# Will this change to a Trainium2 kernel pass its check?

The kernel runs 3 model parts in a row (f5, fnetb, gmlpl) on the 8 cores of one Trainium2 chip. It is written with Tile and Bass and kept as a source tree under src/, which a build step joins into one file. The check builds it, runs it in the instruction-level simulator with the race detector on, and compares the outputs with a reference. The source before the change passes.

## The change

~~~diff
--- a/src/common/consts.py
+++ b/src/common/consts.py
@@ -6,7 +6,7 @@
     Slot("c.zero", (128, 512), BF16, "start", "end"),
     Slot("c.turn", (128, 128), BF16, "start", "f5.qkv"),
     Slot("c.eps", (128, 2), F32, "start", "end"),
-    Slot("c.half", (2, 128), BF16, "start", "fb.down0"),
+    Slot("c.half", (2, 128), BF16, "start", "fb.mix1"),
     Slot("c.avg", (128, 128), F32, "start", "end"),
     Slot("c.dif", (128, 128), F32, "start", "end"),
 ]
--- a/src/common/pe.py
+++ b/src/common/pe.py
@@ -4,6 +4,9 @@
     for i, (lhs, rhs) in enumerate(pairs):
         done = k.nc.tensor.matmul(out, lhsT=lhs, rhs=rhs, start=start and i == 0, stop=stop and i == last)
     return done
+def seed(k, out, rows):
+    for i, x in enumerate(rows):
+        k.nc.tensor.matmul(out, lhsT=k["c.idb"][:], rhs=x, start=i == 0, stop=False)
 def transpose(k, out, in_):
     n = in_.shape[0]
     return k.nc.tensor.transpose(out, in_, k["c.idb"][:n, :n])
--- a/src/f5/hand.py
+++ b/src/f5/hand.py
@@ -1,10 +1,11 @@
 def store_next(k):
     k.exchange.store([(k.outs[0].rearrange("(j p) c -> p j c", p=128)[:, 2:6, 0:768], k["fb.x0"][:])])
-def send(k):
-    y, side, low = k["f5.y"], k["f5.side"], k["f5.low"]
-    parts = [(lambda r, j=j: side[16 * r : 16 * r + 16, j, :], y[16 * j : 16 * j + 16, 768:1024]) for j in range(4)]
-    parts += [(lambda r, j=j: low[16 * r : 16 * r + 16, j, :], y[64 + 16 * j : 80 + 16 * j, :]) for j in range(2)]
-    k.exchange.to_root([side[:], low[:]], parts)
+def send_side(k):
+    y, side = k["f5.y"], k["f5.side"]
+    k.exchange.to_root([side[:]], [(lambda r, j=j: side[16 * r : 16 * r + 16, j, :], y[16 * j : 16 * j + 16, 768:1024]) for j in range(4)])
+def send_low(k):
+    y, low = k["f5.y"], k["f5.low"]
+    k.exchange.to_root([low[:]], [(lambda r, j=j: low[16 * r : 16 * r + 16, j, :], y[64 + 16 * j : 80 + 16 * j, :]) for j in range(2)])
 def store(k):
     out = k.outs[0].rearrange("(j p) c -> p j c", p=128)
     k.exchange.store([(out[:, 2:6, 768:1024], k["f5.side"][:]), (out[:, 0:2, :], k["f5.low"][:])])
--- a/src/fnetb/ffn.py
+++ b/src/fnetb/ffn.py
@@ -1,6 +1,6 @@
 from src.common import bias
-from src.common.ctx import ACT, ALU
-from src.common.pe import accumulate, transpose
+from src.common.ctx import ACT
+from src.common.pe import accumulate, seed, transpose
 from src.fnetb.config import HALF, KD, KH, OWN, W_DOWN, W_UP
 CUTS = ((0, 8), (8, KH))
 def enter(k):
@@ -19,11 +19,11 @@
 def bend(k, hid, bank, cut):
     src = bank[:, 0, : OWN * (cut[1] - cut[0])].rearrange("p (m t) -> p m t", t=OWN)
     return k.tables.activate(hid[:, slice(*cut), :], src, ACT.Gelu_apprx_tanh)
-def down(k, n, hid, bank, tiles, last=KH - 1):
+def down(k, n, hid, bank, tiles, ours=False):
     for t in tiles:
         for h in range(2):
             done = k.nc.tensor.matmul(
-                bank[64 * h : 64 * h + 64, 0, :HALF], lhsT=hid[:, t, :], rhs=W_DOWN[n].view(k, t, HALF * h, HALF), start=t == 0, stop=t == last
+                bank[64 * h : 64 * h + 64, 0, :HALF], lhsT=hid[:, t, :], rhs=W_DOWN[n].view(k, t, HALF * h, HALF), start=t == 0 and not ours, stop=t == KH - 1 and not ours
             )
     return done
 def theirs(k, n):
@@ -40,7 +40,7 @@
             last = down(k, n, k["fb.hidU"], total, range(*cut))
         pipe.mark("pe", last)
     return total
-def run(k, n):
+def run(k, n, residual):
     for i, cut in enumerate(CUTS):
         bank = k.arena.bank("fb.hid", i)
         up(k, n, k["fb.x1T"], bank, cut)
@@ -50,7 +50,8 @@
         copy(out=give[:, cut], in_=total[:, 0, cut])
     k.exchange.to_partner([(k["fb.take"][:], give[:])])
     ours = k.arena.bank("fb.ours")
-    down(k, n, k["fb.hidT"], ours, range(KH), last=None)
+    seed(k, ours[:, 0, :HALF], [x[:] for x in residual])
+    down(k, n, k["fb.hidT"], ours, range(KH), ours=True)
     nc.tensor.matmul(ours[:, 0, :HALF], lhsT=k["c.idb"][:], rhs=k["fb.take"][:], start=False, stop=True)
-    nc.vector.tensor_tensor(out=k["fb.z"][:], in0=ours[:, 0, :HALF], in1=k["fb.res"][:], op=ALU.add)
+    return ours[:, 0, :HALF]
 
--- a/src/fnetb/hand.py
+++ b/src/fnetb/hand.py
@@ -5,7 +5,7 @@
         cut = slice(384 * h, 384 * h + 384)
         k.exchange.gather([(k["fb.x0"][:, :, cut], y[0:64, cut], BY_TOKEN)], i=16)
     for h in range(2):
-        k.nc.vector.tensor_copy(out=k["fb.own"][64 * h : 64 * h + 64, :], in_=y[0:64, 384 * h : 384 * h + 384])
+        k.nc.vector.tensor_copy(out=k["fb.first"][64 * h : 64 * h + 64, :], in_=y[0:64, 384 * h : 384 * h + 384])
 def again(k):
     for h in range(2):
         out = k["fb.x1"][:, :, 384 * h : 384 * h + 384]
--- a/src/fnetb/mix.py
+++ b/src/fnetb/mix.py
@@ -1,5 +1,4 @@
-from src.common.ctx import ALU
-from src.common.pe import accumulate, transpose
+from src.common.pe import accumulate, seed, transpose
 from src.fnetb.config import HALF, KD, W_COS, W_SIN
 def prepare(k):
     ps = k.arena.bank("fb.cst")[:, 0, :].rearrange("p (j c) -> p j c", c=128)
@@ -19,13 +18,15 @@
         for h in range(2):
             k.nc.tensor.matmul(
                 ps[64 * h : 64 * h + 64, :], lhsT=k["fb.ab"][:, c, 64 * s : 64 * s + 64], rhs=w.view(k, c, HALF * h, HALF),
-                start=c + s == 0, stop=c == KD - 1 and s == 1,
+                start=False, stop=c == KD - 1 and s == 1,
             )
-def run(k, n):
+def begin(k, own):
+    ps = k.arena.bank("fb.channels")[:, 0, :HALF]
+    seed(k, ps, [x[:] for x in own])
+    return ps
+def run(k, n, ps):
     for c in range(KD):
         tokens(k, n, c)
-    ps = k.arena.bank("fb.channels")[:, 0, :HALF]
     for c in range(KD):
         channels(k, ps, c)
-    return k.nc.vector.tensor_tensor(out=k["fb.z"][:], in0=ps, in1=k["fb.own"][:], op=ALU.add)
 
--- a/src/fnetb/norm.py
+++ b/src/fnetb/norm.py
@@ -1,26 +1,28 @@
 from src.common.ctx import ACT, ALU
 from src.common.norm import moments
 from src.common.pe import warm
-def run(k, name, out16, out32=None, shift=None):
-    nc, z, st = k.nc, k["fb.z"], k["fb.stat"]
-    moments(k, st[:, 6:8], st[:, 0:6].unsqueeze(1), [z[:]])
+def run(k, name, z, out16, out32=None, shift=None):
+    nc, st = k.nc, k["fb.stat"]
+    moments(k, st[:, 6:8], st[:, 0:6].unsqueeze(1), [z])
     ps = k.arena.bank("fb.moments")[:, 0, :]
     nc.tensor.matmul(ps[:, 0:2], lhsT=k["c.avg"][:], rhs=st[:, 6:8], start=True, stop=True)
     nc.tensor.matmul(ps[:, 2:3], lhsT=k["c.dif"][:], rhs=st[:, 6:7], start=True, stop=True)
     warm(k, 1.1, "fb.warm2")
-    nc.vector.tensor_copy(out=st[:, 9:11], in_=ps[:, 1:3])
-    nc.vector.scalar_tensor_tensor(
-        out=st[:, 11:12], in0=st[:, 10:11], scalar=st[:, 10:11], in1=st[:, 9:10], op0=ALU.mult, op1=ALU.add
-    )
-    k.tables.activate(st[:, 12:13], st[:, 11:12], ACT.Sqrt, bias=k["c.eps"][:, 0:1])
+    nc.scalar.activation(out=st[:, 11:12], in_=ps[:, 2:3], func=ACT.Square)
+    nc.vector.tensor_scalar(out=st[:, 10:11], in0=ps[:, 1:2], scalar1=k["c.eps"][:, 0:1], scalar2=None, op0=ALU.add)
+    k.tables.activate(st[:, 12:13], st[:, 11:12], ACT.Sqrt, bias=st[:, 10:11])
     if name[0] == "a":
         k.tables.swap(ACT.Gelu_apprx_tanh)
     xg = k["fb.xg"]
-    nc.vector.scalar_tensor_tensor(
-        out=xg[:], in0=z[:], scalar=ps[:, 0:1], in1=k[f"fb.g_{name}"][:], op0=ALU.subtract, op1=ALU.mult
-    )
+    nc.vector.scalar_tensor_tensor(out=xg[:], in0=z, scalar=ps[:, 0:1], in1=k[f"fb.g_{name}"][:], op0=ALU.subtract, op1=ALU.mult)
     nc.vector.reciprocal(out=st[:, 12:13], in_=st[:, 12:13])
     for out, add in ((out16, k[f"fb.b_{name}"][:]), (out32, shift)):
         if out is not None:
             nc.vector.scalar_tensor_tensor(out=out, in0=xg[:], scalar=st[:, 12:13], in1=add, op0=ALU.mult, op1=ALU.add)
+def split(k, name, x, high=None):
+    if high is None:
+        high = k[f"{name}h"]
+        k.nc.scalar.copy(out=high[:], in_=x[:])
+    k.nc.vector.tensor_tensor(out=k[f"{name}l"][:], in0=x[:], in1=high[:], op=ALU.subtract)
+    return high, k[f"{name}l"]
 
--- a/src/fnetb/plan.py
+++ b/src/fnetb/plan.py
@@ -5,16 +5,19 @@
     *W_SIN.slots("f5.attend", "fb.mix1"),
     Slot("fb.ct", (128, 512), BF16, "f5.attend", "f5.hand"),
     Slot("fb.cst", (128, 4, 128), BF16, "f5.down", "fb.mix1"),
-    Slot("fb.vec", (2, 10, HALF), BF16, "f5.attend", "fb.down0"),
+    Slot("fb.vec", (2, 10, HALF), BF16, "f5.attend", "fb.mix1"),
     *[Slot(f"fb.{v}_{n}", (128, HALF), BF16, "f5.proj", "fb.down1") for v in "gb" for n in NORMS],
     *W_UP[0].slots("f5.attend", "fb.up0"),
-    *W_DOWN[0].slots("f5.attend", "fb.down0", "f5.proj", (2, 3, 4, 5)),
-    *W_UP[1].slots("f5.proj", "fb.up1", "f5.up", (2,)),
+    *W_DOWN[0].slots("f5.proj", "fb.down0"),
+    *W_UP[1].slots("f5.proj", "fb.up1", "fb.mix0", (2,)),
     *W_DOWN[1].slots("fb.mix0", "fb.down1", "fb.mix1", (4, 5)),
     *[Slot(f"fb.x{n}", (128, 4, 768), BF16, first, last) for n, first, last in ((0, "f5.attend", "g.out"), (1, "f5.hand", "fb.mix1"))],
-    Slot("fb.own", (128, HALF), F32, "f5.hand", "fb.mix1"),
+    Slot("fb.first", (128, HALF), BF16, "f5.hand", "fb.mix0"),
+    Slot("fb.own", (128, HALF), F32, "fb.down0", "fb.mix1"),
+    Slot("fb.ownl", (128, HALF), BF16, "fb.down0", "fb.mix1"),
+    Slot("fb.resh", (128, HALF), BF16, "fb.mix0", "fb.down1"),
+    Slot("fb.resl", (128, HALF), BF16, "fb.mix0", "fb.down1"),
     Slot("fb.ab", (128, KD, 128), BF16, "fb.mix0", "fb.mix1"),
-    Slot("fb.z", (128, HALF), F32, "fb.mix0", "fb.down1"),
     Slot("fb.stat", (128, 16), F32, "fb.mix0", "fb.down1"),
     Slot("fb.xg", (128, HALF), F32, "fb.mix0", "fb.down1"),
     Slot("fb.xa", (128, HALF), BF16, "fb.mix0", "fb.down1"),
--- a/src/gmlpl/inner.py
+++ b/src/gmlpl/inner.py
@@ -57,17 +57,18 @@
         nc.vector.scalar_tensor_tensor(out=at, in0=k["g.total"][:], scalar=st[:, j, MEAN : MEAN + 1], in1=ps, op0=ALU.mult, op1=ALU.subtract)
         nc.vector.scalar_tensor_tensor(out=at, in0=at, scalar=st[:, j, NEG : NEG + 1], in1=k["g.rest"][:], op0=ALU.mult, op1=ALU.add)
         k.tables.activate(at, at, ACT.Gelu_apprx_tanh)
+    k.tables.swap(ACT.Sqrt)
     for j in range(2):
         nc.vector.bn_stats(out=k["g.bn"][:, j, :], in_=v[:, j, :])
     k.exchange.gather([(k["g.bns"][:], k["g.bn"][:], "R p j s -> S p j R s")])
-def other_half(k):
+def other_norm(k):
     nc, st = k.nc, k["g.stat"]
     for j in range(2):
         center(k, k["g.xn"][:, j, :], k["g.x"][:, j, :], st[:, j, MEAN : MEAN + 1], st[:, j, RS : RS + 1])
     flip(k, k["g.xn"], k["g.hT"], [nc.scalar.copy, nc.vector.tensor_copy, nc.scalar.copy])
+def other_half(k):
     for m in range(KC):
         ps = k.arena.bank("g.u", m)[:, 0, :256]
         accumulate(k, ps, [(k["g.wuf"][:, t, 128 * m : 128 * m + 128], k["g.hT"][:, t, :]) for t in range(KX)])
         k.tables.activate(k["g.uT"][:, m, :], ps, ACT.Gelu_apprx_tanh, bias=k["g.bu"][:, m : m + 1])
-    k.tables.swap(ACT.Sqrt)
 
--- a/src/gmlpl/outer.py
+++ b/src/gmlpl/outer.py
@@ -1,17 +1,18 @@
 import concourse.bass as bass
 from src.common import bias
-from src.common.ctx import ALU
+from src.common.ctx import ACT, ALU
 from src.common.norm import center, rstd
-from src.common.pe import accumulate, warm
+from src.common.pe import accumulate
 from src.gmlpl.config import KC, W_OUT, column
-def gate(k):
+def stats(k):
     nc, st = k.nc, k["g.stat"]
     for j in range(2):
         nc.vector.bn_aggr(out=st[:, j, 0:2], in_=k["g.bns"][:, j, :, :])
-    rstd(k, st[:, :, 2:3], st[:, :, 1:2], k["c.eps"][:, 1:2])
+    rstd(k, st[:, :, 2:3], st[:, :, 1:2], k["c.eps"][:, 1:2], ACT.Gelu_apprx_tanh)
     for j in range(2):
         center(k, k["g.vn"][:, j, :], k["g.v"][:, j, :], st[:, j, 0:1], st[:, j, 2:3])
-    warm(k, 1.2, "g.warm3")
+def gate(k):
+    nc = k.nc
     for m in range(KC):
         ps = k.arena.bank("g.side", m)[:, 0, :256]
         accumulate(k, ps, [(k["g.vn"][:, j, 128 * m : 128 * m + 128], k["g.wpT"][:, j, :]) for j in range(2)])
--- a/src/gmlpl/plan.py
+++ b/src/gmlpl/plan.py
@@ -1,16 +1,16 @@
 from src.common.arena import BF16, F32, Banks, Slot
 from src.gmlpl.config import CH, KC, KD, KX, N_ROWS, W_OUT, W_U, W_V
 SLOTS = [
-    *W_U.slots("fb.mix1", "fb.down1"),
-    *W_V.slots("fb.down0", "fb.mix1"),
+    *W_U.slots("fb.up1", "fb.down1"),
+    *W_V.slots("fb.mix0", "fb.mix1"),
     *W_OUT.slots("fb.down1", "g.out"),
-    Slot("g.rows", (32, 128), BF16, "f5.attend", "f5.hand"),
-    Slot("g.cols", (128, N_ROWS), F32, "f5.hand", "g.out"),
-    Slot("g.wp", (128, 2, 256), BF16, "f5.attend", "f5.hand"),
-    Slot("g.wpT", (128, 2, 256), BF16, "f5.hand", "g.out"),
-    Slot("g.ones", (128, 128), BF16, "f5.hand", "fb.mix1"),
-    Slot("g.pos", (128, 256), F32, "f5.hand", "f5.hand"),
-    Slot("g.add", (128, KC, 256), F32, "f5.hand", "g.out"),
+    Slot("g.rows", (32, 128), BF16, "f5.attend", "fb.mix1"),
+    Slot("g.cols", (128, N_ROWS), F32, "fb.mix1", "g.out"),
+    Slot("g.wp", (128, 2, 256), BF16, "f5.attend", "fb.mix1"),
+    Slot("g.wpT", (128, 2, 256), BF16, "fb.mix1", "g.out"),
+    Slot("g.ones", (128, 128), BF16, "fb.mix1", "fb.mix1"),
+    Slot("g.pos", (128, 256), F32, "fb.mix1", "fb.mix1"),
+    Slot("g.add", (128, KC, 256), F32, "fb.mix1", "g.out"),
     Slot("g.x", (128, 2, 768), BF16, "fb.down0", "g.out"),
     Slot("g.x8", (128, 2, 1024), BF16, "g.in", "g.out"),
     Slot("g.stat", (128, 2, 32), F32, "g.in", "g.out"),
@@ -39,14 +39,12 @@
 BANKS = {
     "g.wpT": Banks((6,), 1, BF16),
     "g.cols": Banks((7,)),
-    "g.add": Banks((0, 6)),
+    "g.add": Banks((0, 7)),
     "g.xT": Banks((0, 1, 2), 1, BF16),
     "g.warm": Banks((5,)),
     "g.rows": Banks((5, 6)),
     "g.v": Banks((3, 4)),
     "g.u": Banks((5, 6, 7)),
-    "g.warm2": Banks((4,)),
-    "g.warm3": Banks((7,)),
     "g.side": Banks((0, 1, 2)),
     "g.part": Banks((3, 4, 5, 6)),
     "g.sum": Banks((7,)),
--- a/src/schedule.py
+++ b/src/schedule.py
@@ -18,7 +18,7 @@
 ORDER += [f"fb.{stage}{n}" for n in range(2) for stage in ("mix", "up", "down")] + ["g.in", "g.out", "end"]
 SLOTS = consts.SLOTS + bias.SLOTS + stream.SLOTS + plan.SLOTS + fb_plan.SLOTS + g_plan.SLOTS
 BANKS = plan.BANKS | fb_plan.BANKS | g_plan.BANKS
-TAIL = ("fb.y1T", "fb.take", "g.x", "g.bns", "fb.out", "g.parts", "g.out")
+TAIL = ("fb.y1T", "f5.low", "fb.take", "g.x", "g.bns", "fb.out", "g.parts", "g.out")
 ENGINES = {getattr(mybir.EngineType, name) for name in ("PE", "Activation", "DVE", "Pool", "SP")}
 def run(k):
     with k.tc.sbuf_pool(name="arena", bufs=1) as sbuf, k.tc.psum_pool(name="banks", bufs=1) as psum:
@@ -45,11 +45,10 @@
     g_load.small(k)
     fb_load.fourier(k)
     fb_load.up(k, 0)
-    fb_load.down(k, 0, (0, 1))
     attend.run(k)
     k.stream.pause(k.exchange.last)
-    fb_load.down(k, 0, (2, 3, 4, 5))
-    fb_load.up(k, 1, (0, 1))
+    fb_load.down(k, 0)
+    fb_load.up(k, 1, (0,))
     k.exchange.ready(*(k[name][:] for name in ("f5.g2T", "f5.take", "fb.x0")), sends=5)
     position.mask(k)
     proj.gate(k, 0)
@@ -57,51 +56,58 @@
     proj.run(k)
     ffn.run(k)
     k.stream.pause(arrived=k["f5.g2T"][0:1, 0, 0:1])
-    fb_load.up(k, 1, (2,))
+    fb_load.up(k, 1, (1,))
     fb_hand.enter(k)
     k.stream.pause(arrived=k["fb.x0"][0:1, 0, 0:1])
-    k.exchange.ready(*(k[name][:] for name in ("fb.y1T", "fb.take", "f5.side", "f5.low", "fb.x1")), sends=5)
+    k.exchange.ready(*(k[name][:] for name in ("fb.y1T", "f5.side", "fb.take", "fb.x1")), sends=5)
     fb_mix.prepare(k)
-    fb_load.spread(k, 1)
-    position.prepare(k)
-    position.added(k)
+    warm(k, 3.2, "fb.warm")
 def fnetb(k):
+    own = [k["fb.first"]]
     for n in range(2):
-        fb_mix.run(k, n)
+        z = fb_mix.begin(k, own)
+        fb_mix.run(k, n, z)
         if n == 0:
-            fb_load.down(k, 1, (0, 1, 2, 3))
-            hand.store_next(k)
+            fb_load.up(k, 1, (2,))
+            fb_load.down(k, 1, (0, 1))
+            g_load.half(k, "v")
         else:
             fb_load.down(k, 1, (4, 5))
-            g_load.half(k, "u")
-        fb_norm.run(k, f"a{n}", k["fb.xa"][:], k["fb.res"][:], k["fb.bb"][:, n, :])
+            hand.store_next(k)
+        fb_norm.run(k, f"a{n}", z, k["fb.xa"][:], k["fb.res"][:], k["fb.bb"][:, n, :])
         fb_ffn.enter(k)
-        fb_ffn.run(k, n)
-        k.stream.pause(arrived=k["fb.take"][0:1, 0:1])
+        residual = fb_norm.split(k, "fb.res", k["fb.res"])
+        hand.send_low(k) if n else hand.send_side(k)
+        k.stream.pause(arrived=k["fb.y1T"][0:1, 0, 0:1])
+        g_load.half(k, "u") if n else fb_load.down(k, 1, (2, 3))
+        z = fb_ffn.run(k, n, residual)
         if n == 0:
-            g_load.half(k, "v")
-            hand.send(k)
-            fb_norm.run(k, "b0", k["fb.x2"][:], k["fb.own"][:], k["fb.b_b0"][:])
+            fb_norm.run(k, "b0", z, k["fb.x2"][:], k["fb.own"][:], k["fb.b_b0"][:])
             fb_hand.again(k)
+            own = fb_norm.split(k, "fb.own", k["fb.own"], k["fb.x2"])
             k.stream.pause(arrived=k["fb.x1"][0:1, 0, 0:1])
-            k.exchange.ready(*(k[name][:] for name in TAIL), sends=8)
+            k.exchange.ready(*(k[name][:] for name in TAIL), sends=9)
+            position.prepare(k)
+            fb_load.spread(k, 1)
             inner.prepare_v(k)
-            warm(k, 1.5, "fb.warm")
+            position.added(k)
         else:
-            hand.store(k)
-            fb_norm.run(k, "b1", k["fb.x2"][:])
+            fb_norm.run(k, "b1", z, k["fb.x2"][:])
             fb_hand.leave(k)
             k.stream.pause(arrived=k["g.x"][0:1, 0, 0:1])
             g_load.out(k)
             inner.prepare_u(k)
-            warm(k, 1.5, "g.warm")
+            warm(k, 2.0, "g.warm")
 def gmlpl(k):
     inner.gate_half(k)
     fb_hand.send(k)
     k.stream.pause(arrived=k["g.bns"][0:1, 0, 0, 0:1].bitcast(BF16))
     fb_hand.store(k)
+    hand.store(k)
+    inner.other_norm(k)
+    outer.residual(k)
+    outer.stats(k)
     inner.other_half(k)
-    outer.residual(k)
     outer.gate(k)
     outer.project(k)
     outer.finish(k)
~~~

## Review

The diff moves the calls of position.prepare and position.added into the n == 0 branch of fnetb, around inner.prepare_v; the slots g.cols and g.ones now begin at fb.mix1, and g.rows and g.wp now last until it. Starting from the schedule hunk, in which order does src/schedule.py call these before the change, and what are the stages?

~~~text
$ cat -n src/schedule.py | sed -n '1,80p'
1	from concourse import mybir
2	from src.common import bias, consts, pipeline, stream
3	from src.common.arena import BF16, Arena, BankRing
4	from src.common.exchange import Exchange
5	from src.common.pe import warm
6	from src.common.tables import Tables
7	from src.f5 import attend, ffn, front, hand, load, plan, proj, qkv
8	from src.fnetb import ffn as fb_ffn
9	from src.fnetb import hand as fb_hand
10	from src.fnetb import load as fb_load
11	from src.fnetb import mix as fb_mix
12	from src.fnetb import norm as fb_norm
13	from src.fnetb import plan as fb_plan
14	from src.gmlpl import inner, outer, position
15	from src.gmlpl import load as g_load
16	from src.gmlpl import plan as g_plan
17	ORDER = ["start", "f5.front", "f5.qkv", "f5.attend", "f5.proj", "f5.up", "f5.down", "f5.hand"]
18	ORDER += [f"fb.{stage}{n}" for n in range(2) for stage in ("mix", "up", "down")] + ["g.in", "g.out", "end"]
19	SLOTS = consts.SLOTS + bias.SLOTS + stream.SLOTS + plan.SLOTS + fb_plan.SLOTS + g_plan.SLOTS
20	BANKS = plan.BANKS | fb_plan.BANKS | g_plan.BANKS
21	TAIL = ("fb.y1T", "fb.take", "g.x", "g.bns", "fb.out", "g.parts", "g.out")
22	ENGINES = {getattr(mybir.EngineType, name) for name in ("PE", "Activation", "DVE", "Pool", "SP")}
23	def run(k):
24	    with k.tc.sbuf_pool(name="arena", bufs=1) as sbuf, k.tc.psum_pool(name="banks", bufs=1) as psum:
25	        k.arena = Arena(sbuf, psum, SLOTS, BANKS, ORDER)
26	        k.exchange, k.stream, k.tables, k.pipe = Exchange(k.tc), stream.Stream(k), Tables(k), pipeline.Pipeline(k)
27	        with k.tc.manual_schedule(engines=ENGINES):
28	            f5(k)
29	            fnetb(k)
30	            gmlpl(k)
31	def f5(k):
32	    consts.identity(k)
33	    load.first(k)
34	    k.exchange.ready(k["f5.modrows"][:])
35	    bias.clear(k)
36	    front.run(k)
37	    load.second(k)
38	    qkv.run(k, BankRing(k.arena, "f5.ring"))
39	    load.biases(k)
40	    load.small(k)
41	    fb_load.biases(k)
42	    g_load.biases(k)
43	    fb_load.rows(k)
44	    fb_load.vectors(k)
45	    g_load.small(k)
46	    fb_load.fourier(k)
47	    fb_load.up(k, 0)
48	    fb_load.down(k, 0, (0, 1))
49	    attend.run(k)
50	    k.stream.pause(k.exchange.last)
51	    fb_load.down(k, 0, (2, 3, 4, 5))
52	    fb_load.up(k, 1, (0, 1))
53	    k.exchange.ready(*(k[name][:] for name in ("f5.g2T", "f5.take", "fb.x0")), sends=5)
54	    position.mask(k)
55	    proj.gate(k, 0)
56	    fb_load.spread(k, 0)
57	    proj.run(k)
58	    ffn.run(k)
59	    k.stream.pause(arrived=k["f5.g2T"][0:1, 0, 0:1])
60	    fb_load.up(k, 1, (2,))
61	    fb_hand.enter(k)
62	    k.stream.pause(arrived=k["fb.x0"][0:1, 0, 0:1])
63	    k.exchange.ready(*(k[name][:] for name in ("fb.y1T", "fb.take", "f5.side", "f5.low", "fb.x1")), sends=5)
64	    fb_mix.prepare(k)
65	    fb_load.spread(k, 1)
66	    position.prepare(k)
67	    position.added(k)
68	def fnetb(k):
69	    for n in range(2):
70	        fb_mix.run(k, n)
71	        if n == 0:
72	            fb_load.down(k, 1, (0, 1, 2, 3))
73	            hand.store_next(k)
74	        else:
75	            fb_load.down(k, 1, (4, 5))
76	            g_load.half(k, "u")
77	        fb_norm.run(k, f"a{n}", k["fb.xa"][:], k["fb.res"][:], k["fb.bb"][:, n, :])
78	        fb_ffn.enter(k)
79	        fb_ffn.run(k, n)
80	        k.stream.pause(arrived=k["fb.take"][0:1, 0:1])
~~~

Lines 17 to 67 show the stages and that position.prepare and position.added ran before the loop; lifetimes are placed by Arena, not shown there. The diff changes the exchange calls, sends counts and ready lists, so how does src/common/exchange.py take sends and the ready lists?

~~~text
$ grep -rnE . src/common/exchange.py
1:import concourse.bass as bass
2:from concourse import mybir
3:from concourse.replica_groups import CoreAddress, get_dma_mask_from_physical, logical_to_physical_core_id
4:from src.common.ctx import CORES
5:from src.common.order import until
6:ALL = [list(range(CORES))]
7:ROOT = 0
8:def rank_of(arm):
9:    return arm.logical % CORES
10:def route(arm, rank):
11:    target = logical_to_physical_core_id(arm.logical - rank_of(arm) + rank, arm.node_id_4)
12:    at = CoreAddress.from_physical(target)
13:    return dict(pid=at.pnc, routing_id=at.rid, dma_engine_mask=get_dma_mask_from_physical(arm.pa.phys, target))
14:class Exchange:
15:    def __init__(self, tc):
16:        self.tc, self.block, self.cc, self.sent, self.last = tc, None, None, 0, None
17:    def ready(self, *outs, sends=1):
18:        self.block = self.tc.collective(replica_groups=ALL, shared_outs=list(outs), sems=sends)
19:        self.cc, self.sent = self.block.__enter__(), 0
20:    def _send(self, parts, how, sizes, behind=None):
21:        got, inc = self.cc.sems[self.sent], 0
22:        for out, mine, pattern in parts:
23:            inc += self.cc.remote_dma_broadcast_einops(out, mine, remote_sem=got, sizes=sizes, **{how: pattern})
24:            if behind is not None:
25:                until(self, self.cc.last_trigger.ins, behind)
26:        self.last = self.cc.last_trigger
27:        self.cc.wait_inc(got, inc, acquire=[out for out, _, _ in parts])
28:        self._next()
29:    def _next(self):
30:        self.sent += 1
31:        if self.sent == len(self.cc.sems):
32:            self.block.__exit__(None, None, None)
33:    def gather(self, parts, behind=None, **sizes):
34:        self._send(parts, "repeat", sizes, behind)
35:    def arms(self, *engines):
36:        for arm in self.tc.SwitchCoreId([getattr(mybir.EngineType, e) for e in engines], n=128):
37:            yield arm, rank_of(arm)
38:    def to_partner(self, parts):
39:        got = self.cc.sems[self.sent]
40:        for arm, rank in self.arms("Pool"):
(66 lines in all)
~~~

The schedule moves position.prepare and position.added next to inner.prepare_v, so their order may carry data. The diff hunk in src/gmlpl/inner.py begins at line 57; what do the lines above it read and write?

~~~text
$ cat -n src/gmlpl/inner.py | sed -n '1,75p'
1	from src.common import bias
2	from src.common.ctx import ACT, ALU
3	from src.common.norm import center, moments
4	from src.common.pe import accumulate, transpose
5	from src.gmlpl.config import CH, KC, KD, KX, W_U, W_V, column
6	MEAN, VAR, RS, NEG = 24, 25, 26, 27
7	def fold(k, w, out):
8	    vector, extra = k.nc.vector, k["g.extra"]
9	    for t in range(KX):
10	        if t + KX < KD:
11	            vector.tensor_scalar_mul(extra[:], w.view(k, t + KX, 0, CH), column(k, "g_a0", t + KX))
12	            vector.scalar_tensor_tensor(
13	                out=out[:, t, :], in0=w.view(k, t, 0, CH), scalar=column(k, "g_a0", t), in1=extra[:], op0=ALU.mult, op1=ALU.add
14	            )
15	        else:
16	            vector.tensor_scalar_mul(out[:, t, :], w.view(k, t, 0, CH), column(k, "g_a0", t))
17	def prepare_v(k):
18	    nc, shift = k.nc, k["g.shift"]
19	    fold(k, W_V, k["g.wvf"])
20	    nc.vector.tensor_copy(out=shift[:], in_=k["g.cols"][:, 8:16])
21	    total, rest = (k.arena.bank("g.rows", i)[:, 0, :CH] for i in range(2))
22	    accumulate(k, rest, [(shift[:, t : t + 1].broadcast_to([128, 128]), W_V.view(k, t, 0, CH)) for t in range(KD)] + [bias.pair(k, "g.v", 128, 0, CH)])
23	    nc.scalar.copy(out=k["g.rest"][:], in_=rest)
24	    accumulate(k, total, [(k["g.ones"][:], k["g.wvf"][:, t, :]) for t in range(KX)])
25	    nc.scalar.copy(out=k["g.total"][:], in_=total)
26	def prepare_u(k):
27	    fold(k, W_U, k["g.wuf"])
28	    ps = k.arena.bank("g.cols")[:, 0, :KC]
29	    for m in range(KC):
30	        accumulate(k, ps[:, m : m + 1], [(W_U.view(k, t, 128 * m, 128), k["g.shift"][:, t : t + 1]) for t in range(KD)])
31	    k.nc.vector.tensor_tensor(out=k["g.bu"][:], in0=ps, in1=k["g.cols"][:, 22 : 22 + KC], op=ALU.add)
32	def flip(k, x, out, evacuate):
33	    for b in range(KX // 2):
34	        ps = k.arena.bank("g.xT", b)[:, 0, :].rearrange("p (c t) -> p c t", t=256)
35	        for c in range(2):
36	            for j in range(2):
37	                transpose(k, ps[:, c, 128 * j : 128 * j + 128], x[:, j, 256 * b + 128 * c : 256 * b + 128 * c + 128])
38	        evacuate[b](out=out[:, 2 * b : 2 * b + 2, :], in_=ps[:, :2, :])
39	def stats(k):
40	    st, x = k["g.stat"], k["g.x"]
41	    for j in range(2):
42	        raw = st[:, j, 0:18].rearrange("p (c s) -> p c s", s=6)
43	        moments(k, st[:, j, MEAN : VAR + 1], raw, [x[:, j, 0:512], x[:, j, 512:768], x[:, j, 0:256]])
44	    k.tables.activate(st[:, :, RS : RS + 1], st[:, :, VAR : VAR + 1], ACT.Sqrt, bias=k["c.eps"][:, 1:2])
45	    k.tables.swap(ACT.Gelu_apprx_tanh)
46	    k.nc.vector.reciprocal(out=st[:, :, RS : RS + 1], in_=st[:, :, RS : RS + 1])
47	    k.nc.vector.tensor_scalar_mul(st[:, :, NEG : NEG + 1], st[:, :, RS : RS + 1], -1.0)
48	def gate_half(k):
49	    nc, v, st = k.nc, k["g.v"], k["g.stat"]
50	    flip(k, k["g.x"], k["g.xT"], [nc.scalar.copy] * 3)
51	    sums = [k.arena.bank("g.v", j)[:, 0, :CH] for j in range(2)]
52	    for j, ps in enumerate(sums):
53	        accumulate(k, ps, [(k["g.xT"][:, t, 128 * j : 128 * j + 128], k["g.wvf"][:, t, :]) for t in range(KX)])
54	    stats(k)
55	    for j, ps in enumerate(sums):
56	        at = v[:, j, :]
57	        nc.vector.scalar_tensor_tensor(out=at, in0=k["g.total"][:], scalar=st[:, j, MEAN : MEAN + 1], in1=ps, op0=ALU.mult, op1=ALU.subtract)
58	        nc.vector.scalar_tensor_tensor(out=at, in0=at, scalar=st[:, j, NEG : NEG + 1], in1=k["g.rest"][:], op0=ALU.mult, op1=ALU.add)
59	        k.tables.activate(at, at, ACT.Gelu_apprx_tanh)
60	    for j in range(2):
61	        nc.vector.bn_stats(out=k["g.bn"][:, j, :], in_=v[:, j, :])
62	    k.exchange.gather([(k["g.bns"][:], k["g.bn"][:], "R p j s -> S p j R s")])
63	def other_half(k):
64	    nc, st = k.nc, k["g.stat"]
65	    for j in range(2):
66	        center(k, k["g.xn"][:, j, :], k["g.x"][:, j, :], st[:, j, MEAN : MEAN + 1], st[:, j, RS : RS + 1])
67	    flip(k, k["g.xn"], k["g.hT"], [nc.scalar.copy, nc.vector.tensor_copy, nc.scalar.copy])
68	    for m in range(KC):
69	        ps = k.arena.bank("g.u", m)[:, 0, :256]
70	        accumulate(k, ps, [(k["g.wuf"][:, t, 128 * m : 128 * m + 128], k["g.hT"][:, t, :]) for t in range(KX)])
71	        k.tables.activate(k["g.uT"][:, m, :], ps, ACT.Gelu_apprx_tanh, bias=k["g.bu"][:, m : m + 1])
72	    k.tables.swap(ACT.Sqrt)
~~~

inner.py lines 20 and 24 read g.cols and g.ones, so the writes of both should come first; lines 21 and 28 take banks g.rows and g.cols. Does src/gmlpl/position.py write g.cols and g.ones in prepare, and what does added read once its call follows prepare_v?

~~~text
$ cat -n src/gmlpl/position.py | sed -n '1,60p'
1	from src.common import bias
2	from src.common.ctx import ALU
3	from src.common.pe import accumulate, transpose
4	from src.common.rows import columns
5	from src.gmlpl.config import KC, N_ROWS, column
6	def mask(k):
7	    wp = k["g.wp"]
8	    k.nc.gpsimd.affine_select(
9	        out=wp[:], in_=wp[:], compare_op=ALU.is_ge, fill=0.0, base=0, pattern=[[128, 2], [-1, 256]], channel_multiplier=1
10	    )
11	def prepare(k):
12	    nc, wp, wpT = k.nc, k["g.wp"], k["g.wpT"]
13	    columns(k, k["g.cols"], k["g.rows"], N_ROWS, "g.cols")
14	    ps = k.arena.bank("g.wpT")[:, 0, :512].rearrange("p (s t) -> p s t", s=2)
15	    for t in range(2):
16	        for s in range(2):
17	            transpose(k, ps[:, s, 128 * t : 128 * t + 128], wp[:, t, 128 * s : 128 * s + 128])
18	    nc.vector.tensor_copy(out=wpT[:], in_=ps)
19	def added(k):
20	    nc, rows, pos = k.nc, k.arena.bank("g.add", 0)[:, 0, :256], k.arena.bank("g.add", 1)[:, 0, :256]
21	    nc.vector.memset(k["g.ones"][:], 1.0)
22	    accumulate(k, rows, [(k["g.ones"][:], k["g.wpT"][:, s, :]) for s in range(2)])
23	    accumulate(k, pos, [bias.pair(k, "g.pos", 128, 0, 256)])
24	    nc.scalar.copy(out=k["g.pos"][:], in_=pos)
25	    for m in range(KC):
26	        nc.vector.scalar_tensor_tensor(
27	            out=k["g.add"][:, m, :], in0=rows, scalar=column(k, "b_s0", m), in1=k["g.pos"][:], op0=ALU.mult, op1=ALU.add
28	        )
~~~

The diff moves slot stages and g.add from banks 0 and 6 to 0 and 7, and deletes g.warm2 and g.warm3. What do src/common/arena.py placement rules say about address reuse and bank allocation?

~~~text
$ cat -n src/common/arena.py | sed -n '1,80p'
1	import random
2	from dataclasses import dataclass
3	from concourse import mybir
4	F32, BF16 = mybir.dt.float32, mybir.dt.bfloat16
5	SBUF_BYTES = 206 * 1024
6	BANK_BYTES = 2048
7	WIDTH = {F32: 4, BF16: 2}
8	@dataclass(frozen=True)
9	class Slot:
10	    name: str
11	    shape: tuple
12	    dtype: object
13	    first: str
14	    last: str
15	    @property
16	    def nbytes(self):
17	        size = WIDTH[self.dtype]
18	        for n in self.shape[1:]:
19	            size *= n
20	        return -(-size // 32) * 32
21	def pack(slots, index):
22	    at, done = {}, []
23	    for s in slots:
24	        lo, hi = index[s.first], index[s.last]
25	        spot = 0
26	        for a, b in sorted((a, b) for a, b, i, j in done if i <= hi and lo <= j):
27	            if spot + s.nbytes <= a:
28	                break
29	            spot = max(spot, b)
30	        if spot + s.nbytes > SBUF_BYTES:
31	            return None
32	        at[s.name] = spot
33	        done.append((spot, spot + s.nbytes, lo, hi))
34	    return at
35	def place(slots, order):
36	    index = {stage: i for i, stage in enumerate(order)}
37	    for i, stage in enumerate(order):
38	        live = sum(s.nbytes for s in slots if index[s.first] <= i <= index[s.last])
39	        assert live <= SBUF_BYTES, f"{stage} needs {live} bytes of {SBUF_BYTES}"
40	    for seed in range(400):
41	        noise = random.Random(seed)
42	        span = {s.name: (index[s.last] - index[s.first] + 1) * (1 + (noise.random() if seed else 0)) for s in slots}
43	        at = pack(sorted(slots, key=lambda s: (-span[s.name], -s.nbytes)), index)
44	        if at:
45	            return at
46	    raise AssertionError("no packing found: shorten the life of some slots")
47	@dataclass(frozen=True)
48	class Banks:
49	    firsts: tuple
50	    count: int = 1
51	    dtype: object = F32
52	class Arena:
53	    def __init__(self, sbuf, psum, slots, banks, order):
54	        self.sbuf, self.psum, self.banks = sbuf, psum, banks
55	        self.slots = {s.name: s for s in slots}
56	        assert len(self.slots) == len(slots), "two slots have the same name"
57	        self.at = place(slots, order)
58	        self.live = {}
59	    def __getitem__(self, name):
60	        if name not in self.live:
61	            s, flat = self.slots[name], name.replace(".", "_")
62	            self.live[name] = self.sbuf.tile(list(s.shape), s.dtype, name=flat, tag=flat, offset=self.at[name])
63	        return self.live[name]
64	    def bank(self, use, i=0):
65	        b = self.banks[use]
66	        first = b.firsts[i % len(b.firsts)]
67	        name = f"bank{first}_{b.count}_{'f' if b.dtype == F32 else 'h'}"
68	        shape = [128, b.count, BANK_BYTES // WIDTH[b.dtype]]
69	        return self.psum.tile(shape, b.dtype, name=name, tag=name, offset=first * BANK_BYTES)
70	class BankRing:
71	    def __init__(self, arena, use):
72	        self.arena, self.use, self.turn = arena, use, 0
73	    def next(self):
74	        self.turn += 1
75	        return self.arena.bank(self.use, self.turn - 1)
~~~

The slot tables and bank tables decide which tiles share memory across the moved stages. Which banks does src/ declare?

~~~text
$ grep -rnE 'Banks\(|: Bank' src
src/gmlpl/plan.py:40:    "g.wpT": Banks((6,), 1, BF16),
src/gmlpl/plan.py:41:    "g.cols": Banks((7,)),
src/gmlpl/plan.py:42:    "g.add": Banks((0, 6)),
src/gmlpl/plan.py:43:    "g.xT": Banks((0, 1, 2), 1, BF16),
src/gmlpl/plan.py:44:    "g.warm": Banks((5,)),
src/gmlpl/plan.py:45:    "g.rows": Banks((5, 6)),
src/gmlpl/plan.py:46:    "g.v": Banks((3, 4)),
src/gmlpl/plan.py:47:    "g.u": Banks((5, 6, 7)),
src/gmlpl/plan.py:48:    "g.warm2": Banks((4,)),
src/gmlpl/plan.py:49:    "g.warm3": Banks((7,)),
src/gmlpl/plan.py:50:    "g.side": Banks((0, 1, 2)),
src/gmlpl/plan.py:51:    "g.part": Banks((3, 4, 5, 6)),
src/gmlpl/plan.py:52:    "g.sum": Banks((7,)),
src/fnetb/plan.py:33:    "fb.cst": Banks((4,), 1, BF16),
src/fnetb/plan.py:34:    "fb.spread": Banks((2, 3, 7)),
src/fnetb/plan.py:35:    "fb.warm": Banks((1,)),
src/fnetb/plan.py:36:    "fb.tokens": Banks((0, 1, 2, 3)),
src/fnetb/plan.py:37:    "fb.channels": Banks((4,)),
src/fnetb/plan.py:38:    "fb.moments": Banks((5,)),
src/fnetb/plan.py:39:    "fb.warm2": Banks((7,)),
src/fnetb/plan.py:40:    "fb.x1T": Banks((6,), 1, BF16),
src/fnetb/plan.py:41:    "fb.hid": Banks((0, 1, 2, 7)),
src/fnetb/plan.py:42:    "fb.ours": Banks((3,)),
src/fnetb/plan.py:43:    "fb.theirs": Banks((4,)),
src/f5/plan.py:64:    "f5.mod": Banks((0,), 2),
src/f5/plan.py:65:    "f5.cols": Banks((2,)),
src/f5/plan.py:66:    "f5.flip": Banks((3, 4, 5), 1, BF16),
src/f5/plan.py:67:    "f5.warm": Banks((1,)),
src/f5/plan.py:68:    "f5.ring": Banks(tuple(range(1, 5))),
src/f5/plan.py:69:    "f5.angle": Banks((6, 7)),
src/f5/plan.py:70:    "f5.fold": Banks((7,)),
src/f5/plan.py:71:    "f5.warm2": Banks((0,)),
src/f5/plan.py:72:    "f5.small": Banks((0, 1)),
src/f5/plan.py:73:    "f5.acc": Banks((2, 3)),
src/f5/plan.py:74:    "f5.wide": Banks((4, 6), 2),
src/f5/plan.py:75:    "f5.gate": Banks((0, 1, 3, 7)),
src/f5/plan.py:76:    "f5.bup": Banks((2,)),
src/f5/plan.py:77:    "f5.proj": Banks((4, 5, 6)),
src/f5/plan.py:78:    "f5.h2T": Banks((1, 2), 1, BF16),
src/f5/plan.py:79:    "f5.hid": Banks((0, 1, 2, 3)),
(42 lines in all)
~~~

position.py line 21 sets g.ones inside added and prepare does not, while inner.py line 24 reads it in prepare_v, which the diff puts before added. Is there any other writer of g.ones in src/?

~~~text
$ grep -rnE 'g\.ones|position\.|prepare_v|\.memset\(' src
src/gmlpl/inner.py:17:def prepare_v(k):
src/gmlpl/inner.py:24:    accumulate(k, total, [(k["g.ones"][:], k["g.wvf"][:, t, :]) for t in range(KX)])
src/gmlpl/plan.py:11:    Slot("g.ones", (128, 128), BF16, "f5.hand", "fb.mix1"),
src/gmlpl/position.py:21:    nc.vector.memset(k["g.ones"][:], 1.0)
src/gmlpl/position.py:22:    accumulate(k, rows, [(k["g.ones"][:], k["g.wpT"][:, s, :]) for s in range(2)])
src/schedule.py:54:    position.mask(k)
src/schedule.py:66:    position.prepare(k)
src/schedule.py:67:    position.added(k)
src/schedule.py:88:            inner.prepare_v(k)
src/common/bias.py:5:    k.nc.vector.memset(k["c.bias"][:], 0.0)
src/common/consts.py:19:    nc.gpsimd.memset(k["c.idf"][:], 0.0)
src/common/consts.py:22:    nc.vector.memset(k["c.zero"][:], 0.0)
src/common/consts.py:24:        nc.vector.memset(k["c.eps"][:, i : i + 1], eps)
src/common/consts.py:27:    nc.gpsimd.memset(turn[:], 0.0)
src/common/consts.py:36:    nc.gpsimd.memset(half[:], 1.0)
src/common/consts.py:42:    nc.gpsimd.memset(avg[:], 0.0)
src/common/consts.py:43:    nc.gpsimd.memset(dif[:], 0.0)
src/f5/front.py:46:    until(k, nc.gpsimd.memset(k["f5.v"][:, :, 1, :], 1.0).ins, behind)
src/f5/front.py:48:        nc.gpsimd.memset(k[f"f5.k{h}"][64:128, :], 0.0)
src/f5/front.py:49:        nc.gpsimd.memset(k[f"f5.k{h}"][64:65, :], -1.0)
src/f5/front.py:50:        nc.gpsimd.memset(k[f"f5.q{h}"][64:128, :], 0.0)
~~~

The order prepare_v before added may read g.ones before a write, so the verdict depends on whether the build or the simulator reports that. Which lines of lib/concourse deal with uninitialised or unwritten reads?

~~~text
$ grep -rnE '[Uu]niniti|unwritten|never written|before (it is |being )?writ|read before|without (a )?writ|no writer|stale' lib/concourse
(library or docs, not printed)
~~~

The src/ grep shows position.py line 21 as the one memset of g.ones, and readers at inner.py 24 and position.py 22. The lib/ grep pointed to timeline_sim.py lines 176 and 287, which name a check of uninitialised reads. Where in lib/concourse is that check defined, and does it default to on?

~~~text
$ grep -rnE 'check_uninit|UninitializedRead|uninitialized (read|memory|data|SBUF|PSUM)|[Rr]eading uninit|unallocated' lib/concourse
(library or docs, not printed)
~~~

The same lib/ grep named no refusal in the Tile builder for a first read without a writer. Does lib/concourse/tile.py raise on a tile that is read with no earlier write, which would make the build refuse before the simulator runs?

~~~text
$ grep -rnE 'raise .*(read|writ)|(read|reads|reading).*(no|without|before|never).*(writ|producer)|has_writer|no_writer|no producer' lib/concourse/tile.py
(nothing)
~~~

The tile.py pattern matched nothing, so no such refusal showed there; bass_interp_rust.pyi lines 453 and 1131 give the check a default of on. schedule.py line 27 uses manual_schedule: does lib/concourse/tile.py define it or name program order?

~~~text
$ grep -rnE 'manual_schedule|program order' lib/concourse/tile.py
(library or docs, not printed)
~~~

That grep showed no definition of manual_schedule in tile.py, only a queue comment at line 611, so Tile's handling of program order stays unread. inner.py lines 22 and 24 call accumulate: does src/common/pe.py issue the matmul at once, in call order, or defer it?

~~~text
$ cat -n src/common/pe.py | sed -n '1,25p'
1	WARM_NS = 215
2	def accumulate(k, out, pairs, start=True, stop=True):
3	    last, done = len(pairs) - 1, None
4	    for i, (lhs, rhs) in enumerate(pairs):
5	        done = k.nc.tensor.matmul(out, lhsT=lhs, rhs=rhs, start=start and i == 0, stop=stop and i == last)
6	    return done
7	def transpose(k, out, in_):
8	    n = in_.shape[0]
9	    return k.nc.tensor.transpose(out, in_, k["c.idb"][:n, :n])
10	def warm(k, us, bank):
11	    out, zero = k.arena.bank(bank)[:, 0, :], k["c.zero"]
12	    for _ in range(round(us * 1000 / WARM_NS)):
13	        k.nc.tensor.matmul(out, lhsT=zero[:, 0:128], rhs=zero[:], start=True, stop=True)
~~~

pe.py lines 2 to 6 answer the question: accumulate issues each matmul at once, in call order. The read of g.ones ahead of its memset is settled on the source side; SBUF packing, shared PSUM banks, the changed sends counts and the residual arithmetic stay open. What does the check report?

## Verdict

1. Before the change, schedule.py line 67 calls position.added, whose line 21 memsets g.ones to 1.0 on the vector engine. inner.prepare_v at line 88 follows and reads g.ones as lhsT at inner.py line 24, so the write came first.
2. The change puts position.added after inner.prepare_v. The grep over src/ shows position.py line 21 as the one memset of g.ones; position.prepare (lines 11 to 18) writes g.cols and g.wpT, not g.ones.
3. pe.py lines 2 to 6 issue the matmuls at once. The first use of g.ones is therefore a PE read of a fresh tile, with no earlier write for it to wait for.
4. g.cols is closed: position.prepare passes it to columns before inner.py line 20 reads it.
5. Open: the Arena packing was not computed. Open: g.add now takes banks 0 and 7 while g.rows takes 5 and 6; Tile's ordering was not read. Open: sends=9, send_side, send_low, the seed matmuls and the new queue order; to_root was not read.
6. Open: how the simulator treats bytes that a former tenant of the slot wrote. The .pyi lines 453 and 1131 give check_uninitialized_reads a default of on. The tile.py grep found no refusal.
7. The risk that weighs most is step 3; it likely comes out as a read of unwritten SBUF.

Forecast: bad read.

## The check

~~~text
tile_stack_f5_fnetb_gmlpl.py: 40 modules, 1539 lines
E   concourse.bass_interp.WorkerFailure: Worker process crashed during simulation: 3 (exit code 1), 4 (exit code 1), 5 (exit code 1), 6 (exit code 1), 7 (exit code 1), 8 (exit code 1)
E   Worker 3 raised RuntimeError: Attempt to read data for sbuf tensor g_ones_2746 (id: 161) accessed memory that's potentially conflicting with
E     - fb_wdown0_5_1046 (debug: Some(OpDebugInfo(OpDebugInfoData { op_name: None, tensorizer_id: None, filename: Some("tile_stack_f5_fnetb_gmlpl.py"), lineno: Some(92), bass_funcname: Some("common_arena__Arena.__getitem__"), kernel_name: Some("test_tile_stack_f5_fnetb_gmlpl:timed_kernel"), 
E    [len(self.mem_ids) = 187]
E   caused by RuntimeError: in instruction I-5460: OpDebugInfo(OpDebugInfoData { op_name: None, tensorizer_id: None, filename: Some("tile_stack_f5_fnetb_gmlpl.py"), lineno: Some(183), bass_funcname: Some("common_pe__accumulate"), kernel_name: Some("test_tile_stack_f5_fnetb_gmlpl:timed_kernel"), 
E   (The other workers' errors are in this exception's `raised`, and on stderr.)
1 failed
~~~

## Finding the cause

The check names g_ones_2746, read in accumulate over bytes of fb_wdown0_5_1046, which fits inner.py line 24 ahead of position.py line 21. With the memset in position.prepare, ahead of inner.prepare_v, does the check pass, or does it name another tile?

The message names a read of g_ones_2746, issued from accumulate, that meets bytes belonging to fb_wdown0_5_1046. The reader is likely the matmul at inner.py line 24, in inner.prepare_v, which takes g.ones as lhsT. The one write of g.ones in src/ is the memset at position.py line 21, inside position.added. The change calls position.prepare, fb_load.spread, inner.prepare_v and then position.added, while the old order called position.added before the loop. The matmul therefore has no earlier write to wait for and finds what the down weights left, since W_DOWN[0] has its slots until fb.down0 and g.ones now begins at fb.mix1. The line of the change that set this off is the position.added call placed after inner.prepare_v in the schedule.

~~~diff
--- a/src/gmlpl/position.py
+++ b/src/gmlpl/position.py
@@ -10,6 +10,7 @@
     )
 def prepare(k):
     nc, wp, wpT = k.nc, k["g.wp"], k["g.wpT"]
+    nc.vector.memset(k["g.ones"][:], 1.0)
     columns(k, k["g.cols"], k["g.rows"], N_ROWS, "g.cols")
     ps = k.arena.bank("g.wpT")[:, 0, :512].rearrange("p (s t) -> p s t", s=2)
     for t in range(2):
@@ -18,7 +19,6 @@
     nc.vector.tensor_copy(out=wpT[:], in_=ps)
 def added(k):
     nc, rows, pos = k.nc, k.arena.bank("g.add", 0)[:, 0, :256], k.arena.bank("g.add", 1)[:, 0, :256]
-    nc.vector.memset(k["g.ones"][:], 1.0)
     accumulate(k, rows, [(k["g.ones"][:], k["g.wpT"][:, s, :]) for s in range(2)])
     accumulate(k, pos, [bias.pair(k, "g.pos", 128, 0, 256)])
     nc.scalar.copy(out=k["g.pos"][:], in_=pos)
~~~

The build should still succeed and the read of g.ones should find 1.0 in both matmul groups. The check likely passes; the hazards left open could still show another failure.

~~~text
tile_stack_f5_fnetb_gmlpl.py: 40 modules, 1539 lines
Relative error of output 0 in the simulator: 2.510e-03
Relative error of output 1 in the simulator: 4.025e-03
Relative error of output 2 in the simulator: 5.648e-03
1 passed
~~~

The fix was run again with one part left out at a time (lines of the changed kernel):
- src/gmlpl/position.py:13: needed; without it: E   AssertionError: Releasing unallocated Tile BassTileRelease(name='I-4771', opcode='TileRelease', engine=EngineType.SP, debug=OpDebugInfo(op_name=None, tensorizer_id=None, filename='
- src/gmlpl/position.py:21: not needed, the check passes without it.

What is left of the fix, which passes:

~~~diff
--- a/src/gmlpl/position.py
+++ b/src/gmlpl/position.py
@@ -10,6 +10,7 @@
     )
 def prepare(k):
     nc, wp, wpT = k.nc, k["g.wp"], k["g.wpT"]
+    nc.vector.memset(k["g.ones"][:], 1.0)
     columns(k, k["g.cols"], k["g.rows"], N_ROWS, "g.cols")
     ps = k.arena.bank("g.wpT")[:, 0, :512].rearrange("p (s t) -> p s t", s=2)
     for t in range(2):
~~~

## Why

The changed schedule calls inner.prepare_v before position.added. In prepare_v, inner.py line 24 reads g.ones as lhsT, while the one memset of g.ones in src/ stood in position.added, line 21, so that matmul was issued ahead of any write to the tile. The check reported a read of g_ones_2746, from accumulate, as potentially conflicting with fb_wdown0_5_1046. With the memset moved to position.prepare, called before prepare_v, the check passed. It also passed with the old memset kept in position.added as well.

In the source before the change and in the version that passed, a memset of g.ones is issued before prepare_v reads it; in the change as first checked, which failed, the only one was issued after.

Read before the verdict: src/schedule.py:1-80, src/gmlpl/inner.py:1-75, src/gmlpl/position.py:1-60, src/common/arena.py:1-80, src/common/pe.py:1-25.
